# Will this change to a Trainium2 kernel pass its check?

The kernel runs 3 model parts in a row (pe, gru, lumina) on the 8 cores of one Trainium2 chip. It is written with Tile and Bass and kept as a source tree under src/, which a build step joins into one file. The check builds it, runs it in the instruction-level simulator with the race detector on, and compares the outputs with a reference. The source before the change passes.

## The change

~~~diff
--- a/src/gru/layer.py
+++ b/src/gru/layer.py
@@ -1,6 +1,7 @@
 from src.common import tables
 from src.common.lines import Batch
-from src.gru import load, output, steps
+from src.gru import load, output, state, steps
+from src.gru.config import KC
 def prefetch(k):
     up = k.up_done
     for items, mark in ((load.input_weights(k), up[0]), (load.recurrent_weights(k), up[3]), (load.output_weights(k), up[5])):
@@ -12,9 +13,18 @@
         k.pool.after(line, mark)
     load.small(k, batch)
     return batch
-def run(k, y, small, between=()):
-    sb = k.sb
-    g = steps.run(k, y, small, between)
+class Entry:
+    def __init__(self, k, small):
+        self.k, self.g, self.small, self.spread = k, steps.Steps(), small, None
+    def chunk(self, c, mark):
+        if c == 0:
+            steps.first_state(self.k, self.g, self.small)
+        if c < KC:
+            self.spread = state.spread_input(self.k, c, mark)
+        self.last = mark
+def run(k, entry, between=()):
+    sb, g = k.sb, entry.g
+    steps.run(k, g, entry.spread, entry.last, between)
     tables.use(k, tables.ATTENTION)
     late = output.rows(k, g, 4, 2, 0, [(k.dve, g.mul_n[5])], sb.g_y1[:, 1])
     return g, late, lambda: output.rows(k, g, 0, 4, 2, [(k.act, g.sig_z[5])], sb.g_y1[:, 0])
--- a/src/gru/state.py
+++ b/src/gru/state.py
@@ -1,14 +1,12 @@
 from src.common.names import P
 from src.gru.config import EACH, FIRST_BLOCK, KC, SEQ, STEPS
 BANK_A, BANK_B = 5, 6
-def spread_input(k, y):
-    nc, sb = k.nc, k.sb
-    k.dve.after(k.dve, y[KC - 1])
-    for c in range(KC):
-        src = sb.pe_y0[:, c, SEQ * FIRST_BLOCK : SEQ * (FIRST_BLOCK + STEPS)].rearrange("p (s b) -> p s b", b=SEQ)
-        dst = sb.g_xT[:, c].rearrange("p s (two b) -> p s two b", two=2)
-        inst = nc.vector.tensor_copy(dst, src.unsqueeze(2).broadcast_to([P, STEPS, 2, SEQ]))
-    return k.dve.mark(inst)
+def spread_input(k, c, mark):
+    sb = k.sb
+    src = sb.pe_y0[:, c, SEQ * FIRST_BLOCK : SEQ * (FIRST_BLOCK + STEPS)].rearrange("p (s b) -> p s b", b=SEQ)
+    dst = sb.g_xT[:, c].rearrange("p s (two b) -> p s two b", two=2)
+    k.dve.after(k.dve, mark)
+    return k.dve.mark(k.nc.vector.tensor_copy(dst, src.unsqueeze(2).broadcast_to([P, STEPS, 2, SEQ])))
 def compact(k, g, s):
     k.dve.after(k.act, g.heads[s + 1])
     k.dve.after(k.dve, g.tails[s + 1])
--- a/src/gru/steps.py
+++ b/src/gru/steps.py
@@ -21,12 +21,14 @@
             rhs = by_gate[:, cols, EACH * j : EACH * (j + 1)]
             inst = nc.tensor.matmul(out[32 * j : 32 * j + 32, 0:n], lhsT=k.sb.k_ones[0:1, 0:32], rhs=rhs, start=False, stop=True, skip_group_check=True)
     return k.pe.mark(inst)
-def input_part(k, g, s):
-    sb, x = k.sb, k.sb.g_xT[:, :, s]
+def input_r(k, g, s):
+    sb = k.sb
     k.pe.after(k.dve, g.mul_n.get(s - 2))
-    products(k, x, sb.g_w_in, "r", sb.bank(BANKS_A[s % 2]), True, sb.g_b_in[:, :])
+    products(k, sb.g_xT[:, :, s], sb.g_w_in, "r", sb.bank(BANKS_A[s % 2]), True, sb.g_b_in[:, :])
+def input_zn(k, g, s):
+    sb = k.sb
     k.pe.after(k.act, g.sig_z.get(s - 2))
-    return products(k, x, sb.g_w_in, "z n", sb.bank(BANKS_B[s % 2]), True, sb.g_b_in[:, :])
+    return products(k, sb.g_xT[:, :, s], sb.g_w_in, "z n", sb.bank(BANKS_B[s % 2]), True, sb.g_b_in[:, :])
 def keep_xn(k, g, s, mark):
     sb = k.sb
     k.act.after(k.pe, mark)
@@ -63,30 +65,31 @@
     g.new[s] = k.dve.mark(k.nc.vector.tensor_add(sb.g_h[:, (s + 1) % 2], sb.g_n[:, :], sb.g_u[:, :]))
     k.act.after(k.dve, g.new[s])
     k.dve.after(k.dve, g.new[s])
-def run(k, y, small, between):
-    nc, sb = k.nc, k.sb
-    g = Steps()
+def first_state(k, g, small):
     small.done(k.dve)
     small.done(k.pe)
-    first = k.dve.mark(nc.vector.tensor_copy(sb.g_h[:, 0], sb.g_hb[:, :]))
-    g.turned[0], g.heads[0], g.tails[0] = state.turn(k, 0, [(k.dve, y[7])])
-    spread = state.spread_input(k, y)
+    first = k.dve.mark(k.nc.vector.tensor_copy(k.sb.g_h[:, 0], k.sb.g_hb[:, :]))
+    g.turned[0], g.heads[0], g.tails[0] = state.turn(k, 0, [])
+    k.dve.after(k.dve, first)
+def run(k, g, spread, y_last, between):
     for i in range(2):
         k.stream.wait(k.pe, f"g_w_in{i}")
     k.pe.after(k.dve, spread)
-    k.dve.after(k.dve, first)
-    keep_xn(k, g, 0, input_part(k, g, 0))
+    k.pe.after(k.dve, y_last)
+    input_r(k, g, 0)
+    keep_xn(k, g, 0, input_zn(k, g, 0))
     for i in range(8):
         k.stream.wait(k.pe, f"g_w_back{i}")
     for s in range(STEPS):
         ready = gates(k, g, s, state_part(k, g, s))
         if s + 1 < STEPS:
-            mark = input_part(k, g, s + 1)
+            mark = input_zn(k, g, s + 1)
         if s < len(between):
             between[s]()
         g.turned[s + 1], g.heads[s + 1], g.tails[s + 1] = state.turn(k, s + 1, [(k.dve, ready)])
         keep_state(k, g, s)
         if s + 1 < STEPS:
+            input_r(k, g, s + 1)
             keep_xn(k, g, s + 1, mark)
         g.compact[s] = state.compact(k, g, s)
     return g
--- a/src/lumina/attention.py
+++ b/src/lumina/attention.py
@@ -10,7 +10,7 @@
     for h in range(HEADS):
         ps = sb.bank(BANKS_MAX[h])
         for t in range(TILES):
-            inst = nc.tensor.matmul(ps[:, t * TOKENS : (t + 1) * TOKENS], lhsT=sb.l_qa[0:64, h, t * P : (t + 1) * P], rhs=sb.l_ka[0:64, h], start=True, stop=True)
+            inst = nc.tensor.matmul(ps[:, t * TOKENS : (t + 1) * TOKENS], lhsT=sb.l_qa[:, h, t * P : (t + 1) * P], rhs=sb.l_ka[:, h], start=True, stop=True)
         k.dve.after(k.pe, k.pe.mark(inst))
         maxima[h] = k.dve.mark(nc.vector.reduce_max(out=sb.l_m2[:, 2 * h : 2 * h + 2], in_=ps.rearrange("p (t n) -> p t n", t=TILES), axis=AXIS.X))
     ring = softmax.Pass(BANK_ROWS)
@@ -20,7 +20,7 @@
         ps = sb.bank(BANKS_SCORE[h])
         k.pe.after(k.act, rows[h])
         for t in range(TILES):
-            inst = nc.tensor.matmul(ps[:, t * TOKENS : (t + 1) * TOKENS], lhsT=sb.l_ka[0:65, h, t * P : (t + 1) * P], rhs=sb.l_qa[0:65, h], start=True, stop=True)
+            inst = nc.tensor.matmul(ps[:, t * TOKENS : (t + 1) * TOKENS], lhsT=sb.l_ka[:, h, t * P : (t + 1) * P], rhs=sb.l_qa[:, h], start=True, stop=True)
         k.act.after(k.pe, k.pe.mark(inst))
         probs[h] = k.act.mark(nc.scalar.activation(out=sb.l_PT[:, h].rearrange("p t n -> p (t n)"), in_=ps, func=ACT.Exp, scale=SCALE))
     for h in range(HEADS):
--- a/src/lumina/enter.py
+++ b/src/lumina/enter.py
@@ -3,7 +3,7 @@
 from src.common.names import ALU, P
 from src.lumina import load, mod
 from src.lumina.config import EPS, KC, SHIFT_A, XC
-BANK_X, BANK_N, BANKS_ANGLES = 5, 6, (0, 1)
+BANK_X, BANK_N, BANKS_ANGLES = 5, 6, (4, 7)
 def turn(k, rows, mark, bank, out, copier):
     ps = k.sb.bank_bf(bank)[:, 0 : XC * 32]
     k.pe.after(*mark)
@@ -33,15 +33,21 @@
     k.pool.after(k.dve, turn(k, sb.l_n[0:32, :], (k.dve, n), BANK_N, sb.l_nT[:, :, :], k.dve))
     k.x.gather("nall", sb.l_nall[:, :, :, :].rearrange("p r c t -> p r (c t)"), sb.l_nT[:, :, :].rearrange("p c t -> p (c t)"), (k.pool, "mod"))
     return x
-def prepare(k):
-    nc, sb = k.nc, k.sb
+def load_angles(k):
     batch = Batch(k.tc, "l_angles")
+    k.pool.after(k.pe, k.down_done)
     load.angles(k, batch)
-    nc.vector.memset(sb.l_va[:, :, :, :], 1.0)
-    ones = k.dve.mark(nc.vector.memset(sb.l_ka[64:65, :, :], 1.0))
+    return batch
+def tables(k, batch):
+    sb = k.sb
     batch.done(k.pool)
     jobs = [(sb.l_angn[:, i], out[:, :].rearrange("p (c s b) -> p s c b", s=2, b=16)) for i, out in enumerate((sb.l_cosT, sb.l_sinT))]
-    return rope.tables(k, jobs, sb.l_angx, BANKS_ANGLES), ones
+    return rope.tables(k, jobs, sb.l_angx, BANKS_ANGLES)
+def blank(k):
+    nc, sb = k.nc, k.sb
+    nc.vector.memset(sb.l_qa[64:128, :, :], 0.0)
+    nc.vector.memset(sb.l_ka[64:128, :, :], 1.0)
+    return k.dve.mark(nc.vector.memset(sb.l_va[:, :, :, :], 1.0))
 def spread(k, gains):
     nc, sb = k.nc, k.sb
     k.x.arrived(k.dve, "nall")
--- a/src/lumina/layer.py
+++ b/src/lumina/layer.py
@@ -10,18 +10,21 @@
     def __init__(self, k):
         self.k, self.mark = k, None
         self.silu = mod.condition(k)
+        self.batch, self.angles = enter.load_angles(k), None
     def part(self, first, count):
         self.mark = mod.columns(self.k, self.silu, first, count)
         if first + count == 9:
             mod.send(self.k, self.mark)
-    def calls(self):
-        return [lambda: None, lambda: None] + [lambda i=i: self.part(3 * i, 3) for i in range(3)]
-def run(k, g, late, early, y1):
+    def turn_angles(self):
+        self.angles = enter.tables(self.k, self.batch)
+    def calls(self, first):
+        return [first, self.turn_angles] + [lambda i=i: self.part(3 * i, 3) for i in range(3)]
+def run(k, g, late, early, angles, y1):
     sb = k.sb
     x = enter.norm_and_send(k, g, late)
     y1.send(k, 64, 32, sb.g_y1[0:32, 1], (k.act, late))
     y1.send(k, 0, 64, sb.g_y1[0:64, 0], (k.act, early()))
-    angles, ones = enter.prepare(k)
+    ones = enter.blank(k)
     h = enter.spread(k, mod.gains(k))
     turns, v = project.run(k, h, angles, ones)
     mixed = attention.run(k, turns, v)
--- a/src/lumina/plan.py
+++ b/src/lumina/plan.py
@@ -20,10 +20,10 @@
     ("l_nT", L0 + 1536, (P, 6, 32), BF, "l_in", "l_in"),
     ("l_nall", L0 + 2304, (P, 8, 6, 32), BF, "gru_out", "l_in"),
     ("l_xT", L1, (P, 6, 32), BF, "l_in", "l_wo"),
-    ("l_angn", L1 + 384, (P, 2, 2, 32), BF, "l_in", "l_in"),
-    ("l_angx", L0 + 5376, (P, 8, 2, 32, 2), BF, "l_in", "l_in"),
-    ("l_cosT", L1 + 640, (P, 256), BF, "l_in", "l_qkv"),
-    ("l_sinT", L1 + 1152, (P, 256), BF, "l_in", "l_qkv"),
+    ("l_angx", W0 + 84480, (P, 8, 2, 32, 2), BF, "gru", "gru"),
+    ("l_angn", W0 + 86528, (P, 2, 2, 32), BF, "gru", "gru"),
+    ("l_cosT", W0 + 86784, (P, 256), BF, "gru", "l_qkv"),
+    ("l_sinT", W0 + 87296, (P, 256), BF, "gru", "l_qkv"),
     ("l_recv", V0, (P, 8, 384), BF, "l_in", "l_down"),
     ("l_h2all", V0 + 6144, (P, 8, 12, 32), BF, "l_in", "l_ff"),
     ("l_hT", V0 + 12288, (P, 12, 256), BF, "l_in", "l_qkv"),
--- a/src/pe/attention.py
+++ b/src/pe/attention.py
@@ -63,6 +63,7 @@
         for which in range(2):
             k.pe.after(p.turns[i, which].adder, p.turns[i, which].done)
     k.pe.after(k.dve, p.values[last])
+    k.pe.after(k.pool, p.blank)
     tables.use(k, tables.ATTENTION)
     for unit in max_units(k, s, 0):
         unit()
--- a/src/pe/first.py
+++ b/src/pe/first.py
@@ -4,23 +4,22 @@
 LAST = {3: 0, 7: 1, 9: 2}
 def blank(k):
     nc, sb = k.nc, k.sb
-    nc.vector.memset(sb.pe_va[:, :, 64:192], 1.0)
-    nc.vector.memset(sb.pe_qa[64:128, :, :], 0.0)
-    m = k.dve.mark(nc.vector.memset(sb.pe_ka[64:128, :, :], 0.0))
-    k.dve.after(k.dve, m)
-    return k.dve.mark(nc.vector.memset(sb.pe_ka[64:65, :, :], 1.0))
+    k.pool.chain(nc.gpsimd.memset(sb.pe_va[:, :, 64:192], 1.0))
+    k.pool.chain(nc.gpsimd.memset(sb.pe_qa[64:128, :, :], 0.0))
+    return k.pool.chain(nc.gpsimd.memset(sb.pe_ka[64:128, :, :], 1.0))
 def run(k, loads):
     sb = k.sb
     n, p = norm.Norm(), project.Chunks()
-    blank(k)
     loads.consts.done(k.pe)
+    loads.angles.done(k.pool)
+    jobs = [(sb.pe_angn[:, i, c[0] : c[0] + c[1]], columns(out, c)) for c in CHUNKS for i, out in enumerate((sb.pe_cosT, sb.pe_sinT))]
+    tables = rope.tables(k, jobs, sb.pe_angx, (4, 5))
     norm.stats(k, n, 0, loads.x[0])
     norm.rows(k, n, 0)
     norm.stats(k, n, 1, loads.x[1])
     norm.rows(k, n, 1)
     norm.scale(k, n, 0)
     norm.turn(k, n, 0, (0, 1))
-    scaled, bias = project.fold(k, loads.qkv, loads.early)
     marks = {}
     for t in range(2, TILES + 4):
         if t < TILES:
@@ -30,9 +29,7 @@
             norm.scale(k, n, t - 1)
             norm.turn(k, n, t - 1, (0, 1))
         if t == 3:
-            loads.angles.done(k.pool)
-            jobs = [(sb.pe_angn[:, i, c[0] : c[0] + c[1]], columns(out, c)) for c in CHUNKS for i, out in enumerate((sb.pe_cosT, sb.pe_sinT))]
-            tables = rope.tables(k, jobs, sb.pe_angx, (4, 5))
+            scaled, bias = project.fold(k, loads.qkv, loads.early)
         i = LAST.get(t - 3)
         if i is not None:
             project.turn(k, p, i, CHUNKS[i], tables, k.dve if i == 2 else k.pool)
@@ -41,6 +38,6 @@
         if i is not None:
             marks[i] = project.products(k, p, i, CHUNKS[i], [(k.act, n.copied[t - 1]), (k.dve, scaled)])
             project.raw(k, p, i, CHUNKS[i][3], marks[i])
-    k.norms = n
+    k.norms, p.blank = n, blank(k)
     return p
 
--- a/src/pe/layer.py
+++ b/src/pe/layer.py
@@ -12,12 +12,12 @@
         self.x = [Batch(tc, f"x{t}") for t in range(TILES)]
 def start(k):
     loads = Loads(k)
+    load.angles(k, loads.angles)
+    consts.load(k, loads.consts)
     load.x_tiles(k, loads.x)
+    vectors.load_early(k, loads.early)
+    load.projection_weights(k, loads.qkv)
     vectors.load_late(k, loads.late)
-    consts.load(k, loads.consts)
-    load.projection_weights(k, loads.qkv)
-    vectors.load_early(k, loads.early)
-    load.angles(k, loads.angles)
     return loads
 def run(k):
     nc, sb = k.nc, k.sb
@@ -40,7 +40,6 @@
     tables.use(k, tables.GATES)
     gru_layer.prefetch(k)
     lumina_layer.prefetch_early(k)
-    small = gru_layer.small_loads(k, [(k.pe, k.wo_done)])
-    y = mlp.down(k, act, x2_mark)
-    return y, mlp.rows(k, y), small
+    entry = gru_layer.Entry(k, gru_layer.small_loads(k, [(k.pe, k.wo_done)]))
+    return mlp.down(k, act, x2_mark, entry.chunk), entry
 
--- a/src/pe/mlp.py
+++ b/src/pe/mlp.py
@@ -23,7 +23,7 @@
     bias = sb.v_bdls[:, :].unsqueeze(2).broadcast_to([P, KC, OWN])
     k.dve.after(k.dve, ready)
     return act, k.dve.mark(nc.vector.tensor_tensor(out=sb.pe_x2[:, :, :], in0=sb.pe_x2[:, :, :], in1=bias, op=ALU.add))
-def down(k, act, x2_mark):
+def down(k, act, x2_mark, follow):
     nc, sb = k.nc, k.sb
     y = {}
     for m in range(KC):
@@ -42,6 +42,7 @@
         y[m] = k.dve.mark(
             nc.vector.scalar_tensor_tensor(out=sb.pe_y0[:, m], in0=ps, scalar=vectors.col(k, "pe_ls_m", m), in1=sb.pe_x2[:, m], op0=ALU.mult, op1=ALU.add)
         )
+        follow(m, y[m])
     k.down_done = k.pe.n
     return y
 def rows(k, y):
--- a/src/schedule.py
+++ b/src/schedule.py
@@ -2,18 +2,20 @@
 from src.gru import layer as gru
 from src.lumina import layer as lumina
 from src.pe import layer as pe
+from src.pe import mlp
 def run(k):
     sb = k.sb
     y0, y1, y2 = Rows(k, "y0", 160, 1024), Rows(k, "y1", 96, 768), Rows(k, "y2", 32, 1536)
-    with k.tc.tile_critical(name="pe"):
-        y, (wide, narrow), small = pe.run(k)
-        y0.send(k, 0, 128, sb.pe_y0n[:, 0], (k.act, wide))
-        y0.send(k, 128, 32, sb.pe_y0n[0:32, 1], (k.dve, narrow))
-    with k.tc.tile_critical(name="gru_lumina"):
+    with k.tc.tile_critical(name="trunk"):
+        y, entry = pe.run(k)
         lumina.prefetch_late(k)
         beside = lumina.Beside(k)
-        g, late, early = gru.run(k, y, small, beside.calls())
-        rows = lumina.run(k, g, late, early, y1)
+        def rows_of_y0():
+            wide, narrow = mlp.rows(k, y)
+            y0.send(k, 0, 128, sb.pe_y0n[:, 0], (k.act, wide))
+            y0.send(k, 128, 32, sb.pe_y0n[0:32, 1], (k.dve, narrow))
+        g, late, early = gru.run(k, entry, beside.calls(rows_of_y0))
+        rows = lumina.run(k, g, late, early, beside.angles, y1)
         y2.send(k, 0, 32, sb.l_yn[:, :], (k.act, rows))
         k.x.departed(k.pool, k.x.sent)
         for out in (y0, y1, y2):
~~~

## Review

The diff moves l_angx, l_angn, l_cosT and l_sinT to W0 + 84480 and above, live from "gru", and widens reads of l_qa and l_ka to 128 rows. Which tiles does src/gru/plan.py place at W0 or in other regions, at which offsets and for which phases?

~~~text
$ grep -rnE '^ +\("[a-z0-9_A-Z]+", |^[A-Z0-9_, ]+ = .*|PHASES' src/gru/plan.py
3:W0 = 4096
4:G0 = A0 + 29184 + 10240
5:ROWS = (
6:    ("g_w_in", W0, (P, 6, 2304), BF, "down", "gru"),
7:    ("g_w_back", W0 + 27648, (P, 6, 2304), BF, "down", "gru"),
8:    ("g_w_o", W0 + 55296, (P, 6, 768), BF, "down", "gru_out"),
9:    ("g_h", G0, (P, 2, 192), F32, "down", "gru"),
10:    ("g_hb", G0 + 1536, (P, 192), BF, "down", "gru"),
11:    ("g_hT", G0 + 1920, (P, 6, 7, 32), BF, "down", "gru_out"),
12:    ("g_xT", G0 + 4608, (P, 6, 6, 32), BF, "down", "gru_out"),
13:    ("g_b_in", G0 + 6912, (1, 2304), BF, "down", "gru"),
14:    ("g_b_o", G0 + 11520, (1, 768), BF, "down", "gru_out"),
15:    ("g_r", A0 + 25856, (P, 192), F32, "gru", "gru"),
16:    ("g_z", A0 + 26624, (P, 192), F32, "gru", "gru"),
17:    ("g_xn", A0 + 34688, (P, 2, 192), F32, "gru", "gru"),
18:    ("g_u", A0 + 28160, (P, 192), F32, "gru", "gru"),
19:    ("g_t", A0 + 28928, (P, 192), F32, "gru", "gru"),
20:    ("g_n", A0 + 29696, (P, 192), F32, "gru", "gru"),
21:    ("g_hC", A0 + 33536, (P, 6, 6, 16), BF, "gru", "gru_out"),
22:    ("g_y1", A0 + 30464, (P, 2, 768), BF, "gru", "l_in"),
~~~

src/gru/plan.py line 8 puts g_w_o at W0 + 55296 with 6 times 768 bf16 columns, so gru weights end at W0 + 64512 with this file's W0 of 4096. The sibling plan of the pe layer, whose pe_ tiles the diff touches, decides the rest: which pe tiles reach bytes W0 + 84480 to W0 + 87808, and until which phase?

~~~text
$ cat -n src/pe/plan.py | sed -n '1,70p'
1	from src.common.names import BF, F32, P
2	W_QKV, W_O, W_UP, W_DN, A0 = 4096, 10240, 26624, 92160, 157696
3	X_TILES = W_DN + 45056
4	DN_HEAD = 20
5	ROWS = (
6	    ("w_qkv", W_QKV, (P, 3, 8, P), BF, "start", "qkv"),
7	    ("w_o", W_O, (P, 8, 1024), BF, "start", "wo"),
8	    ("w_up", W_UP, (P, 8, 8, 512), BF, "start", "up"),
9	    ("w_dn", W_DN, (P, DN_HEAD, 1024), BF, "start", "down"),
10	    ("w_dn_tail", W_DN + DN_HEAD * 2048, (P, 32 - DN_HEAD, 1024), BF, "att", "down"),
11	    ("pe_x", X_TILES, (P, 10, 1024), BF, "start", "qkv"),
12	    ("pe_hT", A0, (P, 8, 1280), BF, "start", "qkv"),
13	    ("pe_hn", A0 + 20480, (P, 2, 1024), BF, "start", "qkv"),
14	    ("pe_qb", A0 + 24576, (P, 2, 512), BF, "start", "qkv"),
15	    ("pe_t1", A0 + 26624, (P, 2, 512), BF, "start", "qkv"),
16	    ("pe_t2", W_DN + 40960, (P, 2, 512), BF, "start", "qkv"),
17	    ("pe_cvb", A0 + 28672, (P, P), F32, "start", "qkv"),
18	    ("pe_qa", A0 + 29184, (P, 2, 1280), BF, "start", "att"),
19	    ("pe_ka", A0 + 34304, (P, 2, 1280), BF, "start", "att"),
20	    ("pe_va", A0 + 39424, (P, 10, 256), BF, "start", "att"),
21	    ("pe_cosT", A0 + 44544, (P, 1280), BF, "start", "qkv"),
22	    ("pe_sinT", A0 + 47104, (P, 1280), BF, "start", "qkv"),
23	    ("pe_mixall", A0 + 49664, (P, 8, 160), BF, "start", "wo"),
24	    ("v_bqkv", A0 + 53504, (1, 3, P), BF, "start", "qkv"),
25	    ("pe_angn", A0 + 52224, (P, 2, 10, 32), BF, "start", "qkv"),
26	    ("pe_angx", W_DN + 43008, (P, 8, 2, 32, 2), BF, "start", "qkv"),
27	    ("pe_PT0", A0, (P, 10, 512), BF, "att", "att"),
28	    ("pe_PT1", A0 + 10240, (P, 10, 512), BF, "att", "att"),
29	    ("pe_m2", A0 + 20480, (P, 2, 8, 2), F32, "att", "att"),
30	    ("pe_m1", A0 + 20608, (P, 2, 8), F32, "att", "att"),
31	    ("pe_ln", A0 + 20672, (P, 512), F32, "att", "att"),
32	    ("pe_rl", A0 + 22720, (P, 512), F32, "att", "att"),
33	    ("pe_mix", A0 + 24768, (P, 8, 160), BF, "att", "wo"),
34	    ("pe_xo", A0 + 44544, (P, 2, 1024), BF, "att", "att"),
35	    ("pe_xT", A0 + 52224, (P, 8, 160), BF, "att", "wo"),
36	    ("pe_x2", A0, (P, 8, 160), F32, "wo", "down"),
37	    ("pe_x2b", A0 + 5120, (P, 8, 160), BF, "wo", "wo"),
38	    ("pe_c", A0 + 7680, (P, 8, 160), F32, "wo", "wo"),
39	    ("pe_sq", A0 + 12800, (P, 8, 160), BF, "wo", "wo"),
40	    ("pe_h2", A0 + 15360, (P, 8, 160), BF, "wo", "up"),
41	    ("pe_rstd", A0 + 17920, (P, 2, 160), F32, "wo", "wo"),
42	    ("pe_hid", A0 + 29184, (P, 32, 160), BF, "up", "down"),
43	    ("pe_y0", A0 + 19200, (P, 8, 160), BF, "down", "gru_out"),
44	    ("pe_y0n", A0 + 21760, (P, 2, 1024), BF, "down", "gru"),
45	)
~~~

src/pe/plan.py shows w_up at 26624 to 92160 until "up", and pe_y0n at A0 + 21760, now written beside the recurrence. The diff also puts steps.first_state inside mlp.down and mlp.rows inside step 0. Which PSUM banks do mlp.down and mlp.rows use, and what do their writers wait for?

~~~text
$ cat -n src/pe/mlp.py | sed -n '1,70p'
1	from src.common import vectors
2	from src.common.names import ACT, ALU, P
3	from src.pe.config import HIDDEN, KC, OWN
4	from src.pe.plan import DN_HEAD
5	HC = HIDDEN // P
6	BANKS = (0, 1, 2, 3, 6, 7, 4, 5)
7	BANKS_ROWS = (6, 7)
8	def up(k, ready):
9	    nc, sb = k.nc, k.sb
10	    act = {}
11	    k.pe.after(k.dve, ready)
12	    for j in range(HC):
13	        ps = sb.bank(BANKS[j % 8])[:, 0:OWN]
14	        if j % 4 == 0:
15	            k.stream.wait(k.pe, f"w_up{j // 4}")
16	        k.pe.after(k.act, act.get(j - 8))
17	        for c in range(KC):
18	            inst = nc.tensor.matmul(ps, lhsT=sb.w_up[:, j // 4, c, (j % 4) * P : (j % 4 + 1) * P], rhs=sb.pe_h2[:, c], start=(c == 0), stop=(c == KC - 1))
19	        k.act.after(k.pe, k.pe.mark(inst))
20	        act[j] = k.act.mark(nc.scalar.activation(out=sb.pe_hid[:, j], in_=ps, func=ACT.Gelu_apprx_tanh, bias=vectors.col(k, "pe_b_up", j), scale=1.0))
21	        if j % 4 == 3:
22	            k.up_done[j // 4] = k.pe.n
23	    bias = sb.v_bdls[:, :].unsqueeze(2).broadcast_to([P, KC, OWN])
24	    k.dve.after(k.dve, ready)
25	    return act, k.dve.mark(nc.vector.tensor_tensor(out=sb.pe_x2[:, :, :], in0=sb.pe_x2[:, :, :], in1=bias, op=ALU.add))
26	def down(k, act, x2_mark):
27	    nc, sb = k.nc, k.sb
28	    y = {}
29	    for m in range(KC):
30	        ps = sb.bank(BANKS[m % 4])[:, 0:OWN]
31	        k.pe.after(k.act, act[24 + m % 4])
32	        k.pe.after(k.dve, y.get(m - 4))
33	        for j in range(HC):
34	            if m == 0:
35	                k.pe.after(k.act, act[j])
36	                if j % 4 == 0:
37	                    k.stream.wait(k.pe, f"w_dn{j // 4}")
38	            w = sb.w_dn[:, j] if j < DN_HEAD else sb.w_dn_tail[:, j - DN_HEAD]
39	            inst = nc.tensor.matmul(ps, lhsT=w[:, m * P : (m + 1) * P], rhs=sb.pe_hid[:, j], start=(j == 0), stop=(j == HC - 1))
40	        k.dve.after(k.pe, k.pe.mark(inst))
41	        k.dve.after(k.dve, x2_mark)
42	        y[m] = k.dve.mark(
43	            nc.vector.scalar_tensor_tensor(out=sb.pe_y0[:, m], in0=ps, scalar=vectors.col(k, "pe_ls_m", m), in1=sb.pe_x2[:, m], op0=ALU.mult, op1=ALU.add)
44	        )
45	    k.down_done = k.pe.n
46	    return y
47	def rows(k, y):
48	    nc, sb = k.nc, k.sb
49	    a, b = sb.bank_bf(BANKS_ROWS[0]), sb.bank_bf(BANKS_ROWS[1])[0:32]
50	    for m in range(KC):
51	        k.pe.after(k.dve, y[m])
52	        nc.tensor.transpose(a[:, m * P : (m + 1) * P], sb.pe_y0[:, m, 0:P], sb.k_ident[:, :])
53	        inst = nc.tensor.transpose(b[:, m * P : (m + 1) * P], sb.pe_y0[:, m, P:OWN], sb.k_ident[:, :])
54	    turned = k.pe.mark(inst)
55	    for line in (k.act, k.dve):
56	        line.after(k.pe, turned)
57	        k.x.departed(line, k.x.sent)
58	    wide = k.act.mark(nc.scalar.copy(sb.pe_y0n[:, 0], a))
59	    return wide, k.dve.mark(nc.vector.tensor_copy(sb.pe_y0n[0:32, 1], b))
~~~

The preceding result did not yet show the recurrence's side of the banks. The diff splits input_part into input_r and input_zn and lets first_state run early in src/gru/steps.py. Which banks are BANKS_A and BANKS_B there, how do products, gates and keep_xn start, accumulate and read them, and which waits guard g_xn and the banks?

~~~text
$ cat -n src/gru/steps.py | sed -n '1,80p'
1	from src.common.names import ACT, ALU
2	from src.gru import state
3	from src.gru.config import EACH, GROUPS, KC, STEPS
4	BANKS_A, BANKS_B = (0, 1), (2, 3)
5	GATES = {"r": slice(0, 1), "z": slice(1, 2), "r n": slice(0, 3, 2), "z n": slice(1, 3)}
6	class Steps:
7	    def __init__(self):
8	        self.sig_z, self.mul_n, self.copied, self.turned, self.heads, self.tails = {}, {}, {}, {}, {}, {}
9	        self.new, self.compact = {}, {}
10	def products(k, lhs, w, gates, out, start, bias=None):
11	    nc, cols = k.nc, GATES[gates]
12	    n = EACH * len(range(3)[cols])
13	    for c in range(KC):
14	        by_gate = w[:, c].rearrange("p (g n) -> p g n", g=3)
15	        for j in range(GROUPS):
16	            rhs = by_gate[:, cols, EACH * j : EACH * (j + 1)]
17	            inst = nc.tensor.matmul(out[32 * j : 32 * j + 32, 0:n], lhsT=lhs[:, c], rhs=rhs, start=start and c == 0, stop=c == KC - 1, skip_group_check=True)
18	    if bias is not None:
19	        by_gate = bias.rearrange("p (g n) -> p g n", g=3)
20	        for j in range(GROUPS):
21	            rhs = by_gate[:, cols, EACH * j : EACH * (j + 1)]
22	            inst = nc.tensor.matmul(out[32 * j : 32 * j + 32, 0:n], lhsT=k.sb.k_ones[0:1, 0:32], rhs=rhs, start=False, stop=True, skip_group_check=True)
23	    return k.pe.mark(inst)
24	def input_part(k, g, s):
25	    sb, x = k.sb, k.sb.g_xT[:, :, s]
26	    k.pe.after(k.dve, g.mul_n.get(s - 2))
27	    products(k, x, sb.g_w_in, "r", sb.bank(BANKS_A[s % 2]), True, sb.g_b_in[:, :])
28	    k.pe.after(k.act, g.sig_z.get(s - 2))
29	    return products(k, x, sb.g_w_in, "z n", sb.bank(BANKS_B[s % 2]), True, sb.g_b_in[:, :])
30	def keep_xn(k, g, s, mark):
31	    sb = k.sb
32	    k.act.after(k.pe, mark)
33	    k.act.after(k.dve, g.new.get(s - 2))
34	    g.copied[s] = k.act.mark(k.nc.scalar.copy(sb.g_xn[:, s % 2], sb.bank(BANKS_B[s % 2])[:, EACH : 2 * EACH]))
35	def state_part(k, g, s):
36	    sb, h = k.sb, k.sb.g_hT[:, :, s]
37	    k.pe.after(k.act, g.heads[s])
38	    k.pe.after(k.dve, g.tails[s])
39	    first = products(k, h, sb.g_w_back, "r n", sb.bank(BANKS_A[s % 2]), False)
40	    k.pe.after(k.act, g.copied[s])
41	    return first, products(k, h, sb.g_w_back, "z", sb.bank(BANKS_B[s % 2]), False)
42	def gates(k, g, s, marks):
43	    nc, sb = k.nc, k.sb
44	    a, b = sb.bank(BANKS_A[s % 2]), sb.bank(BANKS_B[s % 2])
45	    old = sb.g_h[:, s % 2]
46	    k.act.after(k.pe, marks[0])
47	    sig_r = k.act.mark(nc.scalar.activation(out=sb.g_r[:, :], in_=a[:, 0:EACH], func=ACT.Sigmoid))
48	    k.act.after(k.pe, marks[1])
49	    k.act.after(k.dve, g.new.get(s - 1))
50	    g.sig_z[s] = k.act.mark(nc.scalar.activation(out=sb.g_z[:, :], in_=b[:, 0:EACH], func=ACT.Sigmoid))
51	    k.dve.after(k.act, sig_r)
52	    g.mul_n[s] = k.dve.chain(nc.vector.tensor_mul(sb.g_t[:, :], sb.g_r[:, :], a[:, EACH : 2 * EACH]))
53	    k.act.after(k.dve, k.dve.mark(nc.vector.tensor_add(sb.g_t[:, :], sb.g_t[:, :], sb.g_xn[:, s % 2])))
54	    tanh = k.act.mark(nc.scalar.activation(out=sb.g_n[:, :], in_=sb.g_t[:, :], func=ACT.Tanh))
55	    k.dve.after(k.act, tanh)
56	    k.dve.chain(nc.vector.tensor_sub(sb.g_u[:, :], old, sb.g_n[:, :]))
57	    k.dve.after(k.act, g.sig_z[s])
58	    k.dve.chain(nc.vector.tensor_mul(sb.g_u[:, :], sb.g_u[:, :], sb.g_z[:, :]))
59	    k.dve.after(k.pe, g.turned[s])
60	    return k.dve.mark(nc.vector.tensor_add(sb.g_hb[:, :], sb.g_n[:, :], sb.g_u[:, :]))
61	def keep_state(k, g, s):
62	    sb = k.sb
63	    g.new[s] = k.dve.mark(k.nc.vector.tensor_add(sb.g_h[:, (s + 1) % 2], sb.g_n[:, :], sb.g_u[:, :]))
64	    k.act.after(k.dve, g.new[s])
65	    k.dve.after(k.dve, g.new[s])
66	def run(k, y, small, between):
67	    nc, sb = k.nc, k.sb
68	    g = Steps()
69	    small.done(k.dve)
70	    small.done(k.pe)
71	    first = k.dve.mark(nc.vector.tensor_copy(sb.g_h[:, 0], sb.g_hb[:, :]))
72	    g.turned[0], g.heads[0], g.tails[0] = state.turn(k, 0, [(k.dve, y[7])])
73	    spread = state.spread_input(k, y)
74	    for i in range(2):
75	        k.stream.wait(k.pe, f"g_w_in{i}")
76	    k.pe.after(k.dve, spread)
77	    k.dve.after(k.dve, first)
78	    keep_xn(k, g, 0, input_part(k, g, 0))
79	    for i in range(8):
80	        k.stream.wait(k.pe, f"g_w_back{i}")
~~~

mlp.py line 7 gives rows banks 6 and 7, line 58 has ACT read bank 6; mlp.down uses 0 to 3; steps.py line 4 gives the gates 0 to 3. The diff context sets state.py BANK_A, BANK_B to 5 and 6. Which bank does each half of state.turn write, and what does PE wait for before overwriting bank 6?

~~~text
$ cat -n src/gru/state.py | sed -n '1,60p'
1	from src.common.names import P
2	from src.gru.config import EACH, FIRST_BLOCK, KC, SEQ, STEPS
3	BANK_A, BANK_B = 5, 6
4	def spread_input(k, y):
5	    nc, sb = k.nc, k.sb
6	    k.dve.after(k.dve, y[KC - 1])
7	    for c in range(KC):
8	        src = sb.pe_y0[:, c, SEQ * FIRST_BLOCK : SEQ * (FIRST_BLOCK + STEPS)].rearrange("p (s b) -> p s b", b=SEQ)
9	        dst = sb.g_xT[:, c].rearrange("p s (two b) -> p s two b", two=2)
10	        inst = nc.vector.tensor_copy(dst, src.unsqueeze(2).broadcast_to([P, STEPS, 2, SEQ]))
11	    return k.dve.mark(inst)
12	def compact(k, g, s):
13	    k.dve.after(k.act, g.heads[s + 1])
14	    k.dve.after(k.dve, g.tails[s + 1])
15	    return k.dve.mark(k.nc.vector.tensor_copy(k.sb.g_hC[:, :, s], k.sb.g_hT[:, :, s + 1, 0:SEQ]))
16	def turn(k, s, ready):
17	    nc, sb = k.nc, k.sb
18	    a, b = sb.bank_bf(BANK_A)[:, 0:P], sb.bank_bf(BANK_B)[:, 0:P]
19	    for line, mark in ready:
20	        k.pe.after(line, mark)
21	    first = k.pe.mark(nc.tensor.transpose(a, sb.g_hb[:, 0:P], sb.k_ident[:, :]))
22	    nc.tensor.transpose(b[0:64], sb.g_hb[:, P:EACH], sb.k_ident[:, :])
23	    second = k.pe.mark(nc.tensor.transpose(b[64:128], sb.g_hb[:, P:EACH], sb.k_ident[:, :]))
24	    k.act.after(k.pe, first)
25	    head = k.act.mark(nc.scalar.copy(sb.g_hT[:, 0:4, s], a.rearrange("p (j b) -> p j b", b=32)))
26	    tail = b.rearrange("p (pair odd b) -> p pair odd b", odd=2, b=32)
27	    k.dve.after(k.pe, second)
28	    nc.vector.tensor_copy(sb.g_hT[0:64, 4:6, s], tail[0:64, :, 0])
29	    return second, head, k.dve.mark(nc.vector.tensor_copy(sb.g_hT[64:128, 4:6, s], tail[64:128, :, 1]))
~~~

state.py line 22 has turn write bank 6 after only the passed marks; turn(1) gets ready alone, so the ACT copy of bank 6 in rows is unwaited there. Also g_r at A0 + 25856 lies in pe_mix, and rows holds the departed waits that the diff moves behind gates(0). Where else in src does any engine wait for departures, and who sends pe_mix?

~~~text
$ grep -rnE 'departed|\.sent\b|pe_mix\b|pe_y0n|\.gather\(|\.arrived\(|down_done|pe\.after\(k\.act' src
src/pe/norm.py:33:    k.pe.after(k.act, s.copied.get(t - 2))
src/pe/output.py:27:        k.x.arrived(k.pe, f"mix{j}")
src/pe/mlp.py:16:        k.pe.after(k.act, act.get(j - 8))
src/pe/mlp.py:31:        k.pe.after(k.act, act[24 + m % 4])
src/pe/mlp.py:35:                k.pe.after(k.act, act[j])
src/pe/mlp.py:45:    k.down_done = k.pe.n
src/pe/mlp.py:57:        k.x.departed(line, k.x.sent)
src/pe/mlp.py:58:    wide = k.act.mark(nc.scalar.copy(sb.pe_y0n[:, 0], a))
src/pe/mlp.py:59:    return wide, k.dve.mark(nc.vector.tensor_copy(sb.pe_y0n[0:32, 1], b))
src/pe/project.py:40:        k.pe.after(k.act, s.raw.get((i - 1, which)))
src/pe/plan.py:33:    ("pe_mix", A0 + 24768, (P, 8, 160), BF, "att", "wo"),
src/pe/plan.py:44:    ("pe_y0n", A0 + 21760, (P, 2, 1024), BF, "down", "gru"),
src/pe/attention.py:35:            k.pe.after(k.act, s.rows[j, h])
src/pe/attention.py:56:        s.divided[j, h] = k.dve.mark(nc.vector.tensor_mul(sb.pe_mix[mine, :, own : own + each], src, rec))
src/pe/attention.py:58:    k.x.scatter(f"mix{j}", sb.pe_mixall[:, :, own : own + each], sb.pe_mix[:, :, own : own + each])
src/gru/steps.py:28:    k.pe.after(k.act, g.sig_z.get(s - 2))
src/gru/steps.py:37:    k.pe.after(k.act, g.heads[s])
src/gru/steps.py:40:    k.pe.after(k.act, g.copied[s])
src/schedule.py:10:        y0.send(k, 0, 128, sb.pe_y0n[:, 0], (k.act, wide))
src/schedule.py:11:        y0.send(k, 128, 32, sb.pe_y0n[0:32, 1], (k.dve, narrow))
src/schedule.py:18:        k.x.departed(k.pool, k.x.sent)
src/schedule.py:20:            out.arrived(k, k.sp)
src/common/results.py:13:            k.x.arrived(line, key)
src/common/rope.py:13:        k.pe.after(k.act, copied.get(g - 2))
src/common/exchange.py:4:        self.left, self.sent = tc.alloc_semaphore("exchange_left"), 0
src/common/exchange.py:8:            self.arrived(*behind)
src/common/exchange.py:11:        self.sent += self.nc.gpsimd.remote_dma_broadcast_local_sem_inc
src/common/exchange.py:13:        return self.sent
src/common/exchange.py:23:    def departed(self, line, sent):
src/common/softmax.py:42:    k.pe.after(k.act, probs_mark)
src/lumina/reduce.py:6:    k.x.departed(line, free)
src/lumina/reduce.py:14:    k.x.arrived(k.pe, key)
src/lumina/output.py:37:    k.x.gather("h2", sb.l_h2all[:, :, :, :].rearrange("p r c t -> p r (c t)"), sb.l_h2[:, :, :].rearrange("p c t -> p (c t)"), (k.pool, "att"))
src/lumina/layer.py:8:        k.stream.push(key, out, in_, [(k.pe, k.down_done)])
src/lumina/layer.py:30:    return mlp.run(k, x2, sum_mark, k.x.sent)
src/lumina/mlp.py:8:    k.x.arrived(k.pe, "h2")
src/lumina/mlp.py:13:        k.pe.after(k.act, silu.get(j - 2))
src/lumina/project.py:27:    k.pe.after(k.act, square)
src/lumina/project.py:48:    k.pe.after(k.act, tables)
src/lumina/mod.py:28:    k.x.gather("mod", sb.l_mod[:, :, :], sb.l_modown[:, :])
(46 lines in all)
~~~

attention.py line 58 scatters pe_mix; departed waits appear at mlp.py 57, schedule.py 18 and lumina/reduce.py 6, though 46 lines in all exceeded the display. exchange.py defines the mechanism. Following scatter and departed there: what does departed wait on, and what do the arrival waits wait on?

~~~text
$ cat -n src/common/exchange.py | sed -n '1,60p'
1	class Exchange:
2	    def __init__(self, tc, nc):
3	        self.tc, self.nc = tc, nc
4	        self.left, self.sent = tc.alloc_semaphore("exchange_left"), 0
5	        self.came = {}
6	    def send(self, key, dst, src, behind=None, **pattern):
7	        if behind:
8	            self.arrived(*behind)
9	        sem = self.tc.alloc_semaphore(f"came_{key}")
10	        self.nc.gpsimd.remote_dma_broadcast_einops(dst, src, sem, self.left, **pattern)
11	        self.sent += self.nc.gpsimd.remote_dma_broadcast_local_sem_inc
12	        self.came[key] = (sem, 16)
13	        return self.sent
14	    def gather(self, key, dst, src, behind=None):
15	        return self.send(key, dst, src, behind, repeat="R p f -> S p R f")
16	    def scatter(self, key, dst, src, behind=None):
17	        return self.send(key, dst, src, behind, rearrange="R p S f -> S p R f")
18	    def arrived(self, line, key):
19	        sem, value = self.came[key]
20	        if line.seen.get(key, 0) < value:
21	            line.e.wait_ge(sem, value)
22	            line.seen[key] = value
23	    def departed(self, line, sent):
24	        if line.seen.get("left", 0) < sent:
25	            line.e.wait_ge(self.left, sent)
26	            line.seen["left"] = sent
~~~

exchange.py lines 10 and 23 to 26: the send is given the local semaphore exchange_left, which departed alone waits on; arrived uses another semaphore, came_. The earlier list was cut at 40 lines. Which uses of departed, exchange_left or wait_ge exist in the whole of src, so that ACT could have met the departure before sig_r(0)?

~~~text
$ grep -rnE 'departed\(|exchange_left|\.left\b|wait_ge|tile_critical|barrier' src
src/pe/mlp.py:57:        k.x.departed(line, k.x.sent)
src/schedule.py:8:    with k.tc.tile_critical(name="pe"):
src/schedule.py:12:    with k.tc.tile_critical(name="gru_lumina"):
src/schedule.py:18:        k.x.departed(k.pool, k.x.sent)
src/common/lines.py:17:            self.e.wait_ge(line.sem, value)
src/common/lines.py:28:            line.e.wait_ge(self.sem, self.n)
src/common/stream.py:11:            self.sp.e.wait_ge(self.sems[lane], 16 * (i // LANES))
src/common/stream.py:22:            line.e.wait_ge(self.sems[lane], value)
src/common/exchange.py:4:        self.left, self.sent = tc.alloc_semaphore("exchange_left"), 0
src/common/exchange.py:10:        self.nc.gpsimd.remote_dma_broadcast_einops(dst, src, sem, self.left, **pattern)
src/common/exchange.py:21:            line.e.wait_ge(sem, value)
src/common/exchange.py:23:    def departed(self, line, sent):
src/common/exchange.py:25:            line.e.wait_ge(self.left, sent)
src/lumina/reduce.py:6:    k.x.departed(line, free)
~~~

Before sig_r(0) ACT has no departure wait left: departed stands at mlp.py 57, now after gates(0), and at schedule.py 18 and reduce.py 6, both outside the steps. Next, the waits themselves, since lines.py 17 issues them: do mark, chain or after add any order that would cover bank 6 or pe_mix without an explicit mark?

~~~text
$ cat -n src/common/lines.py | sed -n '1,60p'
1	class Line:
2	    def __init__(self, tc, engine, name):
3	        self.e, self.name = engine, name
4	        self.sem = tc.alloc_semaphore(f"line_{name}")
5	        self.n = 0
6	        self.seen = {}
7	    def mark(self, inst):
8	        inst.then_inc(self.sem, 1)
9	        self.n += 1
10	        return self.n
11	    def chain(self, inst):
12	        value = self.mark(inst)
13	        self.after(self, value)
14	        return value
15	    def after(self, line, value):
16	        if value and self.seen.get(line.name, 0) < value:
17	            self.e.wait_ge(line.sem, value)
18	            self.seen[line.name] = value
19	class Batch:
20	    def __init__(self, tc, name):
21	        self.name, self.sem, self.n = name, tc.alloc_semaphore(f"batch_{name}"), 0
22	    def load(self, engine, out, in_):
23	        engine.dma_start(out=out, in_=in_).then_inc(self.sem, 16)
24	        self.n += 16
25	        return self
26	    def done(self, line):
27	        if line.seen.get(self.name, 0) < self.n:
28	            line.e.wait_ge(self.sem, self.n)
29	            line.seen[self.name] = self.n
~~~

lines.py shows that after waits until a line's semaphore has reached the given value, unless an earlier wait already covered it, and that mark only increments. In rows_of_y0 the two y0.send lines receive wide and narrow and stand before turn(1). common/results.py appeared in the exchange grep at line 13: does Rows.send make PE wait for wide, or only another engine?

~~~text
$ cat -n src/common/results.py | sed -n '1,40p'
1	from src.common.names import BF, CORES
2	class Rows:
3	    def __init__(self, k, name, rows, width):
4	        self.name, self.pieces = name, []
5	        self.buf = k.nc.dram_tensor(f"rows_{name}", [CORES, rows, width], BF)
6	    def send(self, k, at, n, src, ready):
7	        key = f"{self.name}_{at}"
8	        k.pool.after(*ready)
9	        k.x.send(key, self.buf[:, at : at + n, :], src, repeat="R p f -> S R p f")
10	        self.pieces.append(key)
11	    def arrived(self, k, line):
12	        for key in self.pieces:
13	            k.x.arrived(line, key)
14	        line.e.clobber_nop([line.e.lower_ap(self.buf[:, :, :])])
15	    def store(self, k, out, blocks, first):
16	        n = CORES * 16
17	        dst = out[first * n : (first + blocks) * n, :].rearrange("(i c b) d -> c i (b d)", c=CORES, b=16)
18	        src = self.buf[:, 16 * first : 16 * (first + blocks), :].rearrange("c (i b) d -> c i (b d)", b=16)
19	        k.nc.sync.dma_start(out=dst, in_=src)
~~~

results.py line 8 makes only the pool wait for the ready mark, so Rows.send gives PE no wait for wide. Left is the memory hazard: the diff puts the four angle tables at W0 + 84480 in src/lumina/plan.py. Which lumina tiles lie around those bytes and over l_qa and l_ka rows 64 to 127, and in which phases?

~~~text
$ cat -n src/lumina/plan.py | sed -n '1,65p'
1	from src.common.names import BF, F32, P
2	from src.pe.plan import A0
3	W0 = 68608
4	V0 = 4096
5	L0, L1 = A0, A0 + 29184 + 18048
6	ROWS = (
7	    ("l_w_qkv", W0, (P, 12, 576), BF, "down", "l_qkv"),
8	    ("l_w_o", W0 + 13824, (P, 2, 1536), BF, "down", "l_wo"),
9	    ("l_w_mod", W0 + 19968, (P, 12, 1152), BF, "gru", "gru"),
10	    ("l_w_gate", W0 + 47616, (P, 12, 512), BF, "gru", "l_ff"),
11	    ("l_w_up", W0 + 59904, (P, 12, 512), BF, "gru", "l_ff"),
12	    ("l_w_down", W0 + 72192, (P, 4, 1536), BF, "gru", "l_down"),
13	    ("l_silu", 3264, (P, 12), BF, "start", "gru"),
14	    ("l_modown", 3296, (P, 9), F32, "start", "gru"),
15	    ("l_mod", 3360, (P, 8, 9), F32, "start", "end"),
16	    ("l_g1", 3648, (P, 12), F32, "start", "end"),
17	    ("l_g2", 3712, (P, 12), F32, "start", "end"),
18	    ("l_th", 3776, (P, 12), F32, "start", "gru"),
19	    ("l_n", L0, (P, 768), BF, "l_in", "l_in"),
20	    ("l_nT", L0 + 1536, (P, 6, 32), BF, "l_in", "l_in"),
21	    ("l_nall", L0 + 2304, (P, 8, 6, 32), BF, "gru_out", "l_in"),
22	    ("l_xT", L1, (P, 6, 32), BF, "l_in", "l_wo"),
23	    ("l_angn", L1 + 384, (P, 2, 2, 32), BF, "l_in", "l_in"),
24	    ("l_angx", L0 + 5376, (P, 8, 2, 32, 2), BF, "l_in", "l_in"),
25	    ("l_cosT", L1 + 640, (P, 256), BF, "l_in", "l_qkv"),
26	    ("l_sinT", L1 + 1152, (P, 256), BF, "l_in", "l_qkv"),
27	    ("l_recv", V0, (P, 8, 384), BF, "l_in", "l_down"),
28	    ("l_h2all", V0 + 6144, (P, 8, 12, 32), BF, "l_in", "l_ff"),
29	    ("l_hT", V0 + 12288, (P, 12, 256), BF, "l_in", "l_qkv"),
30	    ("l_sq", V0 + 18432, (P, 3, 256), BF, "l_qkv", "l_qkv"),
31	    ("l_rs", V0 + 19968, (P, 3, 256), F32, "l_qkv", "l_qkv"),
32	    ("l_ln", V0 + 23040, (P, 3, 256), F32, "l_qkv", "l_qkv"),
33	    ("l_qg", V0 + 26112, (P, 3, 256), BF, "l_qkv", "l_qkv"),
34	    ("l_t1", V0 + 27648, (P, 3, 256), BF, "l_qkv", "l_qkv"),
35	    ("l_t2", V0 + 29184, (P, 3, 256), BF, "l_qkv", "l_qkv"),
36	    ("l_qa", V0 + 30720, (P, 3, 256), BF, "l_in", "l_att"),
37	    ("l_ka", V0 + 32256, (P, 3, 256), BF, "l_in", "l_att"),
38	    ("l_va", V0 + 33792, (P, 2, 3, 128), BF, "l_in", "l_att"),
39	    ("l_PT", V0 + 35328, (P, 3, 2, 256), BF, "l_att", "l_att"),
40	    ("l_lnr", V0 + 38400, (P, 2, 256), F32, "l_att", "l_att"),
41	    ("l_rl", V0 + 40448, (P, 2, 256), F32, "l_att", "l_att"),
42	    ("l_m2", V0 + 42496, (P, 6), F32, "l_att", "l_att"),
43	    ("l_mix", V0 + 42528, (P, 2, 256), BF, "l_att", "l_wo"),
44	    ("l_send", V0 + 43552, (P, 8, 12, 32), BF, "l_wo", "l_down"),
45	    ("l_x2", V0 + 18432, (P, 12, 32), F32, "l_wo", "l_down"),
46	    ("l_x2b", V0 + 19968, (P, 12, 32), BF, "l_wo", "l_wo"),
47	    ("l_c", V0 + 20736, (P, 12, 32), F32, "l_wo", "l_wo"),
48	    ("l_sq2", V0 + 22272, (P, 12, 32), BF, "l_wo", "l_wo"),
49	    ("l_rstd", V0 + 23040, (P, 2, 32), F32, "l_wo", "l_wo"),
50	    ("l_h2", V0 + 23296, (P, 12, 32), BF, "l_wo", "l_wo"),
51	    ("l_hid", V0 + 24064, (P, 4, 256), BF, "l_ff", "l_down"),
52	    ("l_sg", V0 + 26112, (P, 2, 256), F32, "l_ff", "l_ff"),
53	    ("l_c2", V0 + 28160, (P, 12, 32), F32, "l_down", "l_down"),
54	    ("l_y", V0 + 29696, (P, 12, 32), BF, "l_down", "end"),
55	    ("l_yn", V0 + 30464, (32, 1536), BF, "l_down", "end"),
56	)
~~~

Lumina W0 is 68608, so the moved tables lie at 153088 up to 156416, past l_w_down (72192 + 12288 = 84480) and inside w_dn_tail, freed by down_done. Old turn(0) also reused bank 6 after rows, across the two tile_critical blocks that the diff merges. What do the docs say of tile_critical blocks and of that boundary?

~~~text
$ grep -rnE 'tile_critical|race detect|[Rr]ace.*(PSUM|DMA|PE|engine)|(PSUM|DMA).*[Rr]ace' docs
(library or docs, not printed)
~~~

The docs pointed to programming-models/02-tile.md line 118: Tile puts no waits among the instructions of a tile_critical body, even on one engine (the sections here name no done=); what the boundary between two sections waits for was not opened. Do the two uncovered overlaps, bank 6 (wide against turn(1)) and pe_mix (its send against g_r), come out as a data race?

## Verdict

1. The change merges two tile_critical sections and moves mlp.rows from before the recurrence to between[0], after gates(0).
2. pe_mix spans A0 + 24768 to A0 + 27328 (8 x 160 x 2 bytes). The scatter at pe/attention.py 58 reads it. g_r starts at A0 + 25856 and g_z at A0 + 26624, so both overlap it.
3. Before, mlp.py 57 made ACT and DVE wait for exchange_left ahead of sig_r(0). Now ACT writes g_r (steps.py 47) and g_z (line 50) first. The other departed waits, schedule.py 18 and reduce.py 6, come later. Arrivals use other semaphores (exchange.py 9, 19). Nothing that was read orders the send's read before the write: this weighs most.
4. Bank 6: wide on ACT reads it (mlp.py 58), then turn(1) on PE overwrites it (state.py 22) after ready alone. That mark needs tanh, which stands ahead of wide on ACT; only the pool waits for wide (results.py 8). Tile adds no wait inside the section. This likely also fires.
5. Moved angle tables lie at 153088 to 156416, in w_dn_tail; the load waits for down_done, and l_w_down ends at 153088. Closed.
6. Banks 0 to 3: y_last and the marks mul_n, sig_z cover reuse. Closed.
7. Open, weighed as less: banks 4 and 7 in rope.tables, the boundary's own waits, and the blanked rows of l_qa and pe_qa.
Result: data race.

Forecast: data race.

## The check

~~~text
tile_stack_pe_gru_lumina.py: 42 modules, 1588 lines
E   concourse.bass_interp.WorkerRaceCondition: Worker process crashed during simulation: 1 (exit code 1), 2 (exit code 1), 3 (exit code 1), 4 (exit code 1), 5 (exit code 1), 6 (exit code 1), 7 (exit code 1), 8 (exit code 1)
E   Worker 1 raised bass_rust.RaceCondition: Single-core race (core 0)
E   WRITE(timed_kernel/g_r_164) without proper synchronization with prior op READ(timed_kernel/pe_mix_143) that updates exchange_left to 16, but this WRITE only waited on exchange_left >= 0. The prior op reads the source of core 0's remote-DMA group 0: 7 of 8 directions arrived; core 0 semaphore 129: arrival value 2, this WRITE is ordered after 16; core 5 semaphore 129: arrival value 4, this WRITE is ordered after 0; core 3 semaphore 129: arrival value 6, this WRITE is ordered after 0; core 7 semaphore 129: arrival value 6, this WRITE is ordered after 0; core 4 semaphore 129: arrival value 6, this WRITE is ordered after 0; core 1 semaphore 129: arrival value 6, this WRITE is ordered after 0; core 6 semaphore 129: arrival value 6, this WRITE is ordered after 0 (semaphore values counted in increments since the start of the program).
E   Prior Instruction I-1183 :  PL RemoteDMABroadcastHostgenTriggerAnt out=[dt.bfloat16@timed_kernel/pe_mixall_133_set:[[1280, 128], [160, 8], [1, 64]]] in=[dt.bfloat16@timed_kernel/pe_mix_143_set:[[1280, 128], [160, 8], [1, 64]]] contiguous_bytes=128 remote_sem=129 remote_sem_name=came_mix0 local_sem_update=SyncUpdate(sync_type='semaphore', id=112, ant_name='exchange_left', update_mode='sem-add-imm', update_value=16, update_reg=None) src_stride_d=320 src_stride_i=262144 src_stride_j=0 dst_stride_s=320 dst_stride_i=262144 dst_stride_j=0 dim_i=128 dim_j=1 dst_shared=False cce=0 cce_dtype=0 replica_group_size=8 port_peer_only=False  layer=timed_kernel
E   Current Instruction I-2531 : ACT Activation wait:S[line_pe]>=257 out=[dt.float32@timed_kernel/g_r_164_set:[[192, 128], [1, 192]]] in=[dt.float32@psum_banks_set:[[4096, 128], [1, 192]], 0, 1, 0] func=ActivationFunctionType.Sigmoid  update:S[line_act]++1 layer=timed_kernel
E   Prior READ AP: PhysicalAccessPattern(ap=[[1280, 128], [1, 64]], offset=640, dtype=dt.bfloat16, dynamic_ap_info=None, memref='timed_kernel/pe_mix_143', memsetref='timed_kernel/pe_mix_143_set', shape_register=None, bass_ap=None)
E   Current WRITE AP: PhysicalAccessPattern(ap=[[192, 128], [1, 192]], offset=0, dtype=dt.float32, dynamic_ap_info=None, memref='timed_kernel/g_r_164', memsetref='timed_kernel/g_r_164_set', shape_register=None, bass_ap=None)
E   Shadow view of prior READ:617
E   Shadow view of current WRITE:1677
E   Prior Instruction Traceback:
E     File "test_sim_stack_pe_gru_lumina.py", line 1161, in test_tile_stack_pe_gru_lumina
E       _rtest()
E     File "test_sim_stack_pe_gru_lumina.py", line 867, in test_tile_stack_pe_gru_lumina
E       _ret = tile_stack_pe_gru_lumina_kernel(tc, ins, outs)
E     File "src/main.py:35, in tile_stack_pe_gru_lumina_kernel
E       schedule__run(k)
E     File "src/schedule.py:10, in schedule__run
E       y, entry = pe_layer__run(k)
E     File "src/pe/layer.py:34, in pe_layer__run
E       s = pe_attention__run(k, projected)
E     File "src/pe/attention.py:71, in pe_attention__run
E       pe_attention__weigh(k, s, j, pe_attention__max_units(k, s, j + 1) if j + 1 < len(pe_config__CHUNKS) else ())
E     File "src/pe/attention.py:58, in pe_attention__weigh
E       k.x.scatter(f"mix{j}", sb.pe_mixall[:, :, own : own + each], sb.pe_mix[:, :, own : own + each])
E     File "src/common/exchange.py:17, in scatter
E       return self.send(key, dst, src, behind, rearrange="R p S f -> S p R f")
E     File "src/common/exchange.py:10, in send
E       self.nc.gpsimd.remote_dma_broadcast_einops(dst, src, sem, self.left, **pattern)
E     File "concourse/bass.py", line 830, in remote_dma_broadcast_einops
E   Current Instruction Traceback:
E     File "test_sim_stack_pe_gru_lumina.py", line 1161, in test_tile_stack_pe_gru_lumina
E       _rtest()
E     File "test_sim_stack_pe_gru_lumina.py", line 867, in test_tile_stack_pe_gru_lumina
E       _ret = tile_stack_pe_gru_lumina_kernel(tc, ins, outs)
E     File "src/main.py:35, in tile_stack_pe_gru_lumina_kernel
E       schedule__run(k)
E     File "src/schedule.py:17, in schedule__run
E       g, late, early = gru_layer__run(k, entry, beside.calls(rows_of_y0))
E     File "src/gru/layer.py:27, in gru_layer__run
...
E     File "src/gru/steps.py:49, in gru_steps__gates
E       sig_r = k.act.mark(nc.scalar.activation(out=sb.g_r[:, :], in_=a[:, 0:gru_config__EACH], func=common_names__ACT.Sigmoid))
E   caused by RuntimeError: in instruction I-2531: OpDebugInfo(OpDebugInfoData { op_name: None, tensorizer_id: None, filename: Some("tile_stack_pe_gru_lumina.py"), lineno: Some(273), bass_funcname: Some("gru_steps__gates"), kernel_name: Some("test_tile_stack_pe_gru_lumina:timed_kernel"), 
E   (The other workers' errors are in this exception's `raised`, and on stderr.)
1 failed
~~~

## Finding the cause

The run confirmed the first hazard: ACT wrote g_r in sig_r without an order after the mix0 send's read of pe_mix, with exchange_left waited on at 0. The bank 6 hazard did not appear in that output. Next: do bank and bank_bf map one number onto the same PSUM bytes?

~~~text
$ grep -rnE 'def bank|BANK[A-Z_]* ?(, BANK[A-Z_]*)* = |\.bank(_bf)?\(|psum' src
src/pe/norm.py:31:    ps = sb.bank_bf(bank).rearrange("p (k t) -> p k t", k=KC)
src/pe/output.py:4:BANKS = (0, 1, 2, 3)
src/pe/output.py:5:BANKS_NORM = (4, 5)
src/pe/output.py:10:        ps = sb.bank_bf(banks[half])[:, 0 : 4 * OWN].rearrange("p (k t) -> p k t", k=4)
src/pe/output.py:33:        ps = sb.bank(BANKS[m % 4])[:, 0:OWN]
src/pe/mlp.py:6:BANKS = (0, 1, 2, 3, 6, 7, 4, 5)
src/pe/mlp.py:7:BANKS_ROWS = (6, 7)
src/pe/mlp.py:13:        ps = sb.bank(BANKS[j % 8])[:, 0:OWN]
src/pe/mlp.py:30:        ps = sb.bank(BANKS[m % 4])[:, 0:OWN]
src/pe/mlp.py:50:    a, b = sb.bank_bf(BANKS_ROWS[0]), sb.bank_bf(BANKS_ROWS[1])[0:32]
src/pe/project.py:4:BANK_Q, BANK_K, BANKS_TURN, BANKS_V = 2, 3, (4, 5), (6, 7)
src/pe/project.py:9:    ps, pv = sb.bank(BANK_Q), sb.bank(BANK_K)[:, 0:P]
src/pe/project.py:39:        ps = sb.bank(bank)[:, 0:n]
src/pe/project.py:44:    ps = sb.bank(BANKS_V[i % 2])[:, 0:n]
src/pe/project.py:59:            k.nc.scalar.activation(out=k.sb.pe_qb[:, which, 0:n], in_=k.sb.bank(bank)[:, 0:n], func=ACT.Identity, bias=k.sb.v_cqk[:, which : which + 1], scale=1.0)
src/pe/project.py:77:    ps = sb.bank(BANKS_V[i % 2])[:, 0:n].rearrange("p (t f) -> p t f", f=P)
src/pe/attention.py:5:BANKS_MAX, BANKS_SCORE, BANKS_OUT = (0, 2), (4, 5), (6, 7)
src/pe/attention.py:44:            s.weighed[j, t, h] = softmax.value_unit(k, sb.bank(BANKS_OUT[h])[:, 0:n], sb.pe_va[:, t, h * P : h * P + P], probs[h][:, t, 0:n], scored[i - 2], t == 0, t == TILES - 1)
src/pe/attention.py:54:        src = sb.bank(BANKS_OUT[h])[mine, 0:n].rearrange("p (c w) -> p c w", w=each)
src/gru/output.py:6:    ps = sb.bank(bank, 2)[0:n]
src/gru/state.py:3:BANK_A, BANK_B = 5, 6
src/gru/state.py:16:    a, b = sb.bank_bf(BANK_A)[:, 0:P], sb.bank_bf(BANK_B)[:, 0:P]
src/gru/steps.py:4:BANKS_A, BANKS_B = (0, 1), (2, 3)
src/gru/steps.py:27:    products(k, sb.g_xT[:, :, s], sb.g_w_in, "r", sb.bank(BANKS_A[s % 2]), True, sb.g_b_in[:, :])
src/gru/steps.py:31:    return products(k, sb.g_xT[:, :, s], sb.g_w_in, "z n", sb.bank(BANKS_B[s % 2]), True, sb.g_b_in[:, :])
src/gru/steps.py:36:    g.copied[s] = k.act.mark(k.nc.scalar.copy(sb.g_xn[:, s % 2], sb.bank(BANKS_B[s % 2])[:, EACH : 2 * EACH]))
src/gru/steps.py:41:    first = products(k, h, sb.g_w_back, "r n", sb.bank(BANKS_A[s % 2]), False)
src/gru/steps.py:43:    return first, products(k, h, sb.g_w_back, "z", sb.bank(BANKS_B[s % 2]), False)
src/gru/steps.py:46:    a, b = sb.bank(BANKS_A[s % 2]), sb.bank(BANKS_B[s % 2])
src/common/norm.py:3:    ps = k.sb.bank(bank)[:, 0:n]
src/common/norm.py:11:    m = k.act.mark(nc.scalar.activation(out=ln, in_=k.sb.bank(bank)[:, 0:n], func=ACT.Ln, scale=1.0 / width, bias=eps))
src/common/norm.py:18:    mean = sb.bank(banks[0])[:, 0:n].unsqueeze(1).broadcast_to([P, chunks, n])
src/common/arena.py:3:BANK = 512
src/common/arena.py:25:        self._psum = nc.alloc_psum_tensor("psum_banks", [P, 8 * BANK], F32)
src/common/arena.py:26:    def bank(self, first, count=1):
src/common/arena.py:27:        return self._psum[:, first * BANK : (first + count) * BANK]
src/common/arena.py:28:    def bank_bf(self, first, count=1):
src/common/arena.py:29:        return self.bank(first, count).bitcast(BF)
src/common/rope.py:11:        ps = sb.bank_bf(banks[g % 2])
src/common/rope.py:26:    ps = sb.bank(bank)[:, 0:n]
(67 lines in all)
~~~

arena.py lines 26 to 29 map bank and bank_bf onto one psum_banks tensor, so bank 6 of mlp.rows and of turn is the same memory. Following the grep hit of steps.py: what stands at the head of the changed run before gates(0), and at which point can ACT wait for the mix sends?

~~~text
$ cat -n src/gru/steps.py | sed -n '37,96p'
37	def state_part(k, g, s):
38	    sb, h = k.sb, k.sb.g_hT[:, :, s]
39	    k.pe.after(k.act, g.heads[s])
40	    k.pe.after(k.dve, g.tails[s])
41	    first = products(k, h, sb.g_w_back, "r n", sb.bank(BANKS_A[s % 2]), False)
42	    k.pe.after(k.act, g.copied[s])
43	    return first, products(k, h, sb.g_w_back, "z", sb.bank(BANKS_B[s % 2]), False)
44	def gates(k, g, s, marks):
45	    nc, sb = k.nc, k.sb
46	    a, b = sb.bank(BANKS_A[s % 2]), sb.bank(BANKS_B[s % 2])
47	    old = sb.g_h[:, s % 2]
48	    k.act.after(k.pe, marks[0])
49	    sig_r = k.act.mark(nc.scalar.activation(out=sb.g_r[:, :], in_=a[:, 0:EACH], func=ACT.Sigmoid))
50	    k.act.after(k.pe, marks[1])
51	    k.act.after(k.dve, g.new.get(s - 1))
52	    g.sig_z[s] = k.act.mark(nc.scalar.activation(out=sb.g_z[:, :], in_=b[:, 0:EACH], func=ACT.Sigmoid))
53	    k.dve.after(k.act, sig_r)
54	    g.mul_n[s] = k.dve.chain(nc.vector.tensor_mul(sb.g_t[:, :], sb.g_r[:, :], a[:, EACH : 2 * EACH]))
55	    k.act.after(k.dve, k.dve.mark(nc.vector.tensor_add(sb.g_t[:, :], sb.g_t[:, :], sb.g_xn[:, s % 2])))
56	    tanh = k.act.mark(nc.scalar.activation(out=sb.g_n[:, :], in_=sb.g_t[:, :], func=ACT.Tanh))
57	    k.dve.after(k.act, tanh)
58	    k.dve.chain(nc.vector.tensor_sub(sb.g_u[:, :], old, sb.g_n[:, :]))
59	    k.dve.after(k.act, g.sig_z[s])
60	    k.dve.chain(nc.vector.tensor_mul(sb.g_u[:, :], sb.g_u[:, :], sb.g_z[:, :]))
61	    k.dve.after(k.pe, g.turned[s])
62	    return k.dve.mark(nc.vector.tensor_add(sb.g_hb[:, :], sb.g_n[:, :], sb.g_u[:, :]))
63	def keep_state(k, g, s):
64	    sb = k.sb
65	    g.new[s] = k.dve.mark(k.nc.vector.tensor_add(sb.g_h[:, (s + 1) % 2], sb.g_n[:, :], sb.g_u[:, :]))
66	    k.act.after(k.dve, g.new[s])
67	    k.dve.after(k.dve, g.new[s])
68	def first_state(k, g, small):
69	    small.done(k.dve)
70	    small.done(k.pe)
71	    first = k.dve.mark(k.nc.vector.tensor_copy(k.sb.g_h[:, 0], k.sb.g_hb[:, :]))
72	    g.turned[0], g.heads[0], g.tails[0] = state.turn(k, 0, [])
73	    k.dve.after(k.dve, first)
74	def run(k, g, spread, y_last, between):
75	    for i in range(2):
76	        k.stream.wait(k.pe, f"g_w_in{i}")
77	    k.pe.after(k.dve, spread)
78	    k.pe.after(k.dve, y_last)
79	    input_r(k, g, 0)
80	    keep_xn(k, g, 0, input_zn(k, g, 0))
81	    for i in range(8):
82	        k.stream.wait(k.pe, f"g_w_back{i}")
83	    for s in range(STEPS):
84	        ready = gates(k, g, s, state_part(k, g, s))
85	        if s + 1 < STEPS:
86	            mark = input_zn(k, g, s + 1)
87	        if s < len(between):
88	            between[s]()
89	        g.turned[s + 1], g.heads[s + 1], g.tails[s + 1] = state.turn(k, s + 1, [(k.dve, ready)])
90	        keep_state(k, g, s)
91	        if s + 1 < STEPS:
92	            input_r(k, g, s + 1)
93	            keep_xn(k, g, s + 1, mark)
94	        g.compact[s] = state.compact(k, g, s)
95	    return g
~~~

steps.py shows nothing between the head of run and line 49 that waits for exchange_left, and turn(1) at line 89 waits for ready alone. Any other bank for mlp.rows must stay free until wide and narrow finish. rope.py came up in the bank grep, and enter.py calls it in step 1: when does rope.tables write its two banks?

~~~text
$ cat -n src/common/rope.py | sed -n '1,40p'
1	from src.common.names import ALU, P
2	def tables(k, jobs, wide, banks):
3	    nc, sb = k.nc, k.sb
4	    turned, copied = {}, {}
5	    for g, (angles, out) in enumerate(jobs):
6	        n, slot = angles.shape[1], 4 * (g % 2)
7	        k.pool.after(k.pe, turned.get(g - 2))
8	        for h in range(2):
9	            src = angles.unsqueeze(3).broadcast_to([P, n, 32, 2])
10	            spread = k.pool.mark(nc.gpsimd.tensor_copy(wide[:, slot : slot + n, h], src))
11	        ps = sb.bank_bf(banks[g % 2])
12	        k.pe.after(k.pool, spread)
13	        k.pe.after(k.act, copied.get(g - 2))
14	        for t in range(n):
15	            src = wide[:, slot + t].rearrange("p h i two -> p (h i two)")
16	            inst = nc.tensor.transpose(ps[:, t * P : (t + 1) * P], src, sb.k_ident[:, :])
17	        turned[g] = k.pe.mark(inst)
18	        k.act.after(k.pe, turned[g])
19	        copied[g] = k.act.mark(nc.scalar.copy(out, ps[:, 0 : n * P].rearrange("p (t c b) -> p t c b", c=8, b=16)))
20	    return copied[len(jobs) - 1]
21	class Turn:
22	    cos = sin = done = turned = None
23	def rotate(k, raw, raw_mark, n, cos, sin, bank, bank_free, t1, t2, before, outs, adder):
24	    nc, sb, r = k.nc, k.sb, Turn()
25	    r.adder = adder
26	    ps = sb.bank(bank)[:, 0:n]
27	    for line in (k.pe, k.pool):
28	        line.after(*raw_mark)
29	    k.pe.after(*bank_free)
30	    r.turned = k.pe.mark(nc.tensor.matmul(ps, lhsT=sb.k_turn[:, :], rhs=raw, start=True, stop=True))
31	    if before:
32	        k.pool.after(before.adder, before.done)
33	        k.dve.after(before.adder, before.done)
34	    r.cos = k.pool.mark(nc.gpsimd.tensor_mul(t1, raw, cos))
35	    k.dve.after(k.pe, r.turned)
36	    r.sin = k.dve.mark(nc.vector.tensor_mul(t2, ps, sin))
37	    adder.after(k.pool, r.cos)
38	    adder.after(k.dve, r.sin)
39	    for rows, dst in outs:
40	        inst = adder.e.tensor_tensor(out=dst, in0=t1[rows], in1=t2[rows], op=ALU.add)
~~~

rope.py line 16 transposes into both banks; in step 1 it follows state_part(1), which waits for heads[1] on ACT and tails[1] on DVE. Banks 4 and 7 are thus released before rope.tables. The diff also moved project.fold to t equal 3 in src/pe/first.py: do fold and products in project.py keep their waits?

~~~text
$ cat -n src/pe/project.py | sed -n '1,60p'
1	from src.common import rope
2	from src.common.names import ACT, ALU, P
3	from src.pe.config import CHUNKS, KC
4	BANK_Q, BANK_K, BANKS_TURN, BANKS_V = 2, 3, (4, 5), (6, 7)
5	def fold(k, weights, early):
6	    nc, sb = k.nc, k.sb
7	    weights.done(k.pe)
8	    early.done(k.pe)
9	    ps, pv = sb.bank(BANK_Q), sb.bank(BANK_K)[:, 0:P]
10	    for i in range(2):
11	        for c in range(KC):
12	            nc.tensor.matmul(ps[:, i : i + 1], lhsT=sb.w_qkv[:, i, c], rhs=sb.v_ba[:, c : c + 1], start=(c == 0), stop=False)
13	        inst = nc.tensor.matmul(ps[:, i : i + 1], lhsT=sb.v_bqkv[:, i], rhs=sb.k_ones[0:1, 0:1], start=False, stop=True)
14	    qk = k.pe.mark(inst)
15	    for c in range(KC):
16	        nc.tensor.matmul(pv, lhsT=sb.v_ba[:, c : c + 1].broadcast_to([P, P]), rhs=sb.w_qkv[:, 2, c], start=(c == 0), stop=False)
17	    v = k.pe.mark(nc.tensor.matmul(pv, lhsT=sb.k_ones[0:1, :], rhs=sb.v_bqkv[:, 2], start=False, stop=True))
18	    early.done(k.dve)
19	    gains = k.dve.mark(nc.vector.tensor_copy(sb.v_gaf[:, :], sb.v_ga[:, :]))
20	    k.dve.after(k.pe, qk)
21	    nc.vector.tensor_copy(sb.v_cqk[:, :], ps[:, 0:2])
22	    k.act.after(k.pe, v)
23	    bias = k.act.mark(nc.scalar.copy(sb.pe_cvb[:, :], pv))
24	    k.dve.after(k.pe, v)
25	    k.dve.after(k.dve, gains)
26	    for c in range(KC):
27	        inst = nc.vector.tensor_scalar_mul(sb.w_qkv[:, :, c], sb.w_qkv[:, :, c], sb.v_gaf[:, c : c + 1])
28	    return k.dve.mark(inst), bias
29	class Chunks:
30	    def __init__(self):
31	        self.raw, self.turns, self.values = {}, {}, {}
32	def products(k, s, i, chunk, ready):
33	    nc, sb = k.nc, k.sb
34	    _, _, t0, n, _, _ = chunk
35	    for line, mark in ready:
36	        k.pe.after(line, mark)
37	    marks = []
38	    for which, bank in enumerate((BANK_Q, BANK_K)):
39	        ps = sb.bank(bank)[:, 0:n]
40	        k.pe.after(k.act, s.raw.get((i - 1, which)))
41	        for c in range(KC):
42	            inst = nc.tensor.matmul(ps, lhsT=sb.w_qkv[:, which, c], rhs=sb.pe_hT[:, c, t0 : t0 + n], start=(c == 0), stop=(c == KC - 1))
43	        marks.append(k.pe.mark(inst))
44	    ps = sb.bank(BANKS_V[i % 2])[:, 0:n]
45	    k.pe.after(k.dve, s.values.get(i - 2))
46	    for t in range(n // P):
47	        for c in range(KC):
48	            at = t0 + t * P
49	            inst = nc.tensor.matmul(ps[:, t * P : (t + 1) * P], lhsT=sb.pe_hT[:, c, at : at + P], rhs=sb.w_qkv[:, 2, c], start=(c == 0), stop=(c == KC - 1))
50	    marks.append(k.pe.mark(inst))
51	    return marks
52	def raw(k, s, i, n, marks):
53	    for which, bank in enumerate((BANK_Q, BANK_K)):
54	        k.act.after(k.pe, marks[which])
55	        before = s.turns.get((i - 1, which))
56	        if before:
57	            k.act.after(k.pool, before.cos)
58	        s.raw[i, which] = k.act.mark(
59	            k.nc.scalar.activation(out=k.sb.pe_qb[:, which, 0:n], in_=k.sb.bank(bank)[:, 0:n], func=ACT.Identity, bias=k.sb.v_cqk[:, which : which + 1], scale=1.0)
60	        )
~~~

project.py line 23 has ACT copy bank 3 in fold, and products overwrites bank 3 at line 42, for the first chunk after the ready marks alone, so what covers that copy is the ACT mark n.copied passed in. In the changed src/pe/first.py fold stands at t equal 3: does copied[t - 1] come before or after the bias copy on ACT?

~~~text
$ cat -n src/pe/first.py | sed -n '1,44p'
1	from src.common import rope
2	from src.pe import norm, project
3	from src.pe.config import CHUNKS, TILES, columns
4	LAST = {3: 0, 7: 1, 9: 2}
5	def blank(k):
6	    nc, sb = k.nc, k.sb
7	    k.pool.chain(nc.gpsimd.memset(sb.pe_va[:, :, 64:192], 1.0))
8	    k.pool.chain(nc.gpsimd.memset(sb.pe_qa[64:128, :, :], 0.0))
9	    return k.pool.chain(nc.gpsimd.memset(sb.pe_ka[64:128, :, :], 1.0))
10	def run(k, loads):
11	    sb = k.sb
12	    n, p = norm.Norm(), project.Chunks()
13	    loads.consts.done(k.pe)
14	    loads.angles.done(k.pool)
15	    jobs = [(sb.pe_angn[:, i, c[0] : c[0] + c[1]], columns(out, c)) for c in CHUNKS for i, out in enumerate((sb.pe_cosT, sb.pe_sinT))]
16	    tables = rope.tables(k, jobs, sb.pe_angx, (4, 5))
17	    norm.stats(k, n, 0, loads.x[0])
18	    norm.rows(k, n, 0)
19	    norm.stats(k, n, 1, loads.x[1])
20	    norm.rows(k, n, 1)
21	    norm.scale(k, n, 0)
22	    norm.turn(k, n, 0, (0, 1))
23	    marks = {}
24	    for t in range(2, TILES + 4):
25	        if t < TILES:
26	            norm.stats(k, n, t, loads.x[t])
27	            norm.rows(k, n, t)
28	        if t - 1 < TILES:
29	            norm.scale(k, n, t - 1)
30	            norm.turn(k, n, t - 1, (0, 1))
31	        if t == 3:
32	            scaled, bias = project.fold(k, loads.qkv, loads.early)
33	        i = LAST.get(t - 3)
34	        if i is not None:
35	            project.turn(k, p, i, CHUNKS[i], tables, k.dve if i == 2 else k.pool)
36	            project.values(k, p, i, CHUNKS[i], marks[i][2], bias)
37	        i = LAST.get(t - 1)
38	        if i is not None:
39	            marks[i] = project.products(k, p, i, CHUNKS[i], [(k.act, n.copied[t - 1]), (k.dve, scaled)])
40	            project.raw(k, p, i, CHUNKS[i][3], marks[i])
41	    k.norms, p.blank = n, blank(k)
42	    return p
~~~

At t equal 4 products waits for copied[3], issued after the bias copy of t equal 3, so bank 3 stays covered if copied is the ACT mark that line 39 passes. The diff also lets the maxima and score matmuls of src/lumina/attention.py read blanked rows of l_qa and l_ka: where in src/lumina are ones and angles waited for, and which banks are used there?

~~~text
$ grep -rnE '\bones\b|angles|turns|BANKS?_?[A-Z]* |BANK' src/lumina
src/lumina/output.py:5:BANKS, BANK_SUM, BANKS_NORM = (0, 1, 2, 6), 7, (3, 4)
src/lumina/output.py:14:        ps = sb.bank(BANKS[m % 4])[:, 0:TOKENS]
src/lumina/output.py:22:    att, mark = reduce.total(k, "att", BANK_SUM, [])
src/lumina/output.py:34:        KC, OWN, WIDTH, sb.k_eps[:, 1:2], BANKS_NORM, sb.l_h2[:, :, :], lambda i: sb.l_g2[:, i : i + 1], lambda i: mod.vector(k, SHIFT_M, i),
src/lumina/layer.py:13:        self.batch, self.angles = enter.load_angles(k), None
src/lumina/layer.py:18:    def turn_angles(self):
src/lumina/layer.py:19:        self.angles = enter.tables(self.k, self.batch)
src/lumina/layer.py:21:        return [first, self.turn_angles] + [lambda i=i: self.part(3 * i, 3) for i in range(3)]
src/lumina/layer.py:22:def run(k, g, late, early, angles, y1):
src/lumina/layer.py:27:    ones = enter.blank(k)
src/lumina/layer.py:29:    turns, v = project.run(k, h, angles, ones)
src/lumina/layer.py:30:    mixed = attention.run(k, turns, v)
src/lumina/mlp.py:4:BANKS_GATE, BANKS_UP, BANKS_DOWN, BANK_SUM, BANK_ROWS = (0, 2), (1, 6), (3, 4, 5, 7), 0, 1
src/lumina/mlp.py:12:        gate, up = sb.bank(BANKS_GATE[j % 2])[:, 0:TOKENS], sb.bank(BANKS_UP[j % 2])[:, 0:TOKENS]
src/lumina/mlp.py:32:        ps = sb.bank(BANKS_DOWN[m % 4])[:, 0:TOKENS]
src/lumina/mlp.py:40:    ff, mark = reduce.total(k, "ff", BANK_SUM, [])
src/lumina/mlp.py:46:    ps = sb.bank_bf(BANK_ROWS, 2)[0:32]
src/lumina/project.py:4:BANKS_MEAN, BANKS_V = (3, 4, 5), (6, 7)
src/lumina/project.py:26:    ms = sb.bank(BANKS_MEAN[i])[:, 0:TOKENS]
src/lumina/project.py:29:    m = norm.root(k, BANKS_MEAN[i], TOKENS, mean, 1, sb.k_eps[:, 1:2], sb.l_ln[:, i], sb.l_rs[:, i])
src/lumina/project.py:35:    ps = sb.bank(BANKS_V[t])[:, 0:192]
src/lumina/project.py:44:def run(k, h, tables, ones):
src/lumina/project.py:46:    raws, squares, turns = {}, {}, {}
src/lumina/project.py:54:    k.act.after(k.dve, ones)
src/lumina/project.py:61:        turns[i] = rope.rotate(k, sb.l_qg[:, i], (k.dve, normed[i]), TOKENS, sb.l_cosT[:, :], sb.l_sinT[:, :], i, (k.dve, normed[i]), sb.l_t1[:, i], sb.l_t2[:, i], None, plan[i][1], k.dve)
src/lumina/project.py:62:    return turns, v
src/lumina/mod.py:4:BANK = 7
src/lumina/mod.py:16:    ps = sb.bank(BANK)
src/lumina/mod.py:27:    k.pool.after(k.dve, k.dve.mark(nc.vector.tensor_add(sb.l_modown[:, :], sb.bank(BANK)[:, 0:9], vectors.col(k, "lumina_b_mod", 0, 9))))
src/lumina/enter.py:6:BANK_X, BANK_N, BANKS_ANGLES = 5, 6, (4, 7)
src/lumina/enter.py:32:    x = turn(k, y, (k.act, rows_mark), BANK_X, sb.l_xT[:, :, :], k.act)
src/lumina/enter.py:33:    k.pool.after(k.dve, turn(k, sb.l_n[0:32, :], (k.dve, n), BANK_N, sb.l_nT[:, :, :], k.dve))
src/lumina/enter.py:36:def load_angles(k):
src/lumina/enter.py:37:    batch = Batch(k.tc, "l_angles")
src/lumina/enter.py:39:    load.angles(k, batch)
src/lumina/enter.py:45:    return rope.tables(k, jobs, sb.l_angx, BANKS_ANGLES)
src/lumina/attention.py:4:BANKS_MAX, BANK_ROWS, BANKS_SCORE, BANKS_OUT = (3, 4, 5), (6, 7), (0, 1, 2), (3, 4, 5)
src/lumina/attention.py:5:def run(k, turns, v):
src/lumina/attention.py:8:    k.pe.after(k.dve, turns[2].done)
src/lumina/attention.py:11:        ps = sb.bank(BANKS_MAX[h])
(46 lines in all)
~~~

attention.py line 8 makes PE wait for turns[2].done on DVE, a later DVE mark than the blanks of l_qa and l_ka; mod uses bank 7 from step 2 on, after heads[2]. That covers bank 7 there. Does an early departure wait on ACT, with mlp.rows on banks 4 and 7, cure the race and leave bank 6 to turn alone?

The message names ACT's write of g_r in gates(0), ordered after exchange_left >= 0, against the mix0 scatter of pe_mix (src/pe/attention.py 58), whose departure raises exchange_left to 16. g_r starts at A0 + 25856 and pe_mix ends at A0 + 27328. The ACT wait stood in mlp.rows (line 57), ahead of the recurrence; the changed src/schedule.py calls rows through between[0], after gates(0). The cure is the departure wait on ACT in steps.run before gates(0), also ahead of the y0 sends. The same move leaves bank 6 open: wide reads it on ACT while turn(1) waits for ready alone. Rows on banks 4 and 7 closes that, since rope.tables writes them after state_part(1) waits for heads[1] and tails[1].

~~~diff
--- a/src/gru/steps.py
+++ b/src/gru/steps.py
@@ -78,6 +78,7 @@
     k.pe.after(k.dve, y_last)
     input_r(k, g, 0)
     keep_xn(k, g, 0, input_zn(k, g, 0))
+    k.x.departed(k.act, k.x.sent)
     for i in range(8):
         k.stream.wait(k.pe, f"g_w_back{i}")
     for s in range(STEPS):
--- a/src/pe/mlp.py
+++ b/src/pe/mlp.py
@@ -4,7 +4,7 @@
 from src.pe.plan import DN_HEAD
 HC = HIDDEN // P
 BANKS = (0, 1, 2, 3, 6, 7, 4, 5)
-BANKS_ROWS = (6, 7)
+BANKS_ROWS = (4, 7)
 def up(k, ready):
     nc, sb = k.nc, k.sb
     act = {}
~~~

The check likely passes: sig_r in step 0 is ordered after the departures of all mix sends, and PE overwrites banks 4 and 7 only after wide and narrow. If a race remains, it likely lies in a part of the change that was not read, such as the loads at the start.

~~~text
tile_stack_pe_gru_lumina.py: 42 modules, 1589 lines
Relative error of output 0 in the simulator: 2.944e-03
Relative error of output 1 in the simulator: 3.911e-03
Relative error of output 2 in the simulator: 4.379e-03
1 passed
~~~

The fix was run again with one part left out at a time (lines of the changed kernel):
- src/gru/steps.py:81: needed; without it: E   concourse.bass_interp.WorkerRaceCondition: Worker process crashed during simulation: 1 (exit code 1), 2 (exit code 1), 3 (exit code 1), 4 (exit code 1), 5 (exit code 1), 6 (exit code 1), 7 (exit c
- src/pe/mlp.py:7: needed; without it: E   concourse.bass_interp.WorkerRaceCondition: Worker process crashed during simulation: 1 (exit code 1), 2 (exit code 1), 3 (exit code 1), 4 (exit code 1), 5 (exit code 1), 6 (exit code 1), 7 (exit c

## Why

The change moved mlp.rows, with its waits on exchange_left, behind gates(0). ACT then wrote g_r, whose bytes from A0 + 25856 overlap pe_mix, with no order after the mix0 scatter's read. The first run's RaceCondition names that pair: the write waited on exchange_left >= 0, while the send raises it to 16. With the ACT wait restored in src/gru/steps.py and rows on banks (4, 7) the check passed; leaving out either part ended in WorkerRaceCondition. Both of the latter messages are cut before any tile, so the link of the second part to bank 6, read by ACT in rows and overwritten by turn(1), rests on the source lines. In the first run, with ACT's departure wait after sig_r(0), the write of g_r raced; in the version that passed, as before the change, that wait preceded sig_r(0).

Read before the verdict: src/pe/plan.py:1-70, src/pe/mlp.py:1-70, src/gru/steps.py:1-80, src/gru/state.py:1-60, src/common/exchange.py:1-60, src/common/lines.py:1-60, src/common/results.py:1-40, src/lumina/plan.py:1-65.
